# Will this change to a Trainium2 kernel pass its check?

The kernel runs 3 model parts in a row (vitl, musicgen, llama1b) on the 8 cores of one Trainium2 chip. It is written with Tile and Bass and kept as a source tree under src/, which a build step joins into one file. The check builds it, runs it in the instruction-level simulator with the race detector on, and compares the outputs with a reference. The source before the change passes.

## The change

~~~diff
--- a/src/common/stream.py
+++ b/src/common/stream.py
@@ -2,6 +2,7 @@
 from src.common.dims import P
 from src.common.order import whole
 SLOTS = 8
+RUN = 512
 class Weight:
     def __init__(self, step, cols):
         self.step, self.cols, self.by_index = step, cols, {}
@@ -36,7 +37,8 @@
                     s = self.n % SLOTS
                     if count[s]:
                         nc.sync.wait_ge(self.sem[s], 16 * count[s])
-                    nc.sync.dma_start(out=t[:], in_=view[:, i * step : (i + 1) * step, :]).then_inc(self.sem[s], 16)
+                    run = dict(max_dma_last_dim=RUN) if step == 1 else {}
+                    nc.sync.dma_start(out=t[:], in_=view[:, i * step : (i + 1) * step, :], **run).then_inc(self.sem[s], 16)
                     count[s] += 1
                     done[(self.sem[s], 16 * count[s])] = whole(t)
                     self.n += 1
--- a/src/schedule.py
+++ b/src/schedule.py
@@ -76,8 +76,6 @@
     musicgen.feed_forward(k)
     combine.run(k, tiles[11:])
     rows_out.store(k, 0)
-    k.stream.load(weights.LLAMA_ROWS, (k.go, 8))
-    k.stream.load(weights.LLAMA_GATE_UP, (k.go, 9))
 def llama_layer(k):
     with llama_rows.opened(k) as cc:
         llama_rows.run(k)
--- a/src/weights.py
+++ b/src/weights.py
@@ -1,17 +1,15 @@
 from src.llama1b.config import L as LLAMA
 from src.musicgen.config import L as MUSICGEN
 from src.vitl.config import L as VITL
-HEADS, OUT, FEED_FORWARD = (("w_q", 1), ("w_k", 1), ("w_v", 1)), ("w_o", 4), (("w_up", 2), ("w_down", 2))
+HEADS, OUT, FEED_FORWARD = (("w_q", 1), ("w_k", 1), ("w_v", 1)), ("w_o", 8), (("w_up", 8), ("w_down", 4))
 def named(layer, *entries):
     return tuple((layer + name, *rest) for name, *rest in entries)
 FIRST = named(VITL, *HEADS)
 START = named(VITL, OUT) + named(MUSICGEN, ("w_ck", 1), ("w_cv", 1)) + named(VITL, *FEED_FORWARD)
 VITL_OUT = named(MUSICGEN, *HEADS)
-VITL_FEED_FORWARD = named(MUSICGEN, OUT, ("w_cq", 4, 0, 1))
-VITL_FINISH = named(MUSICGEN, ("w_cq", 4, 1, 4))
-MUSICGEN_HEADS = named(MUSICGEN, ("w_co", 4), FEED_FORWARD[0])
-MUSICGEN_OUT = named(MUSICGEN, FEED_FORWARD[1]) + named(LLAMA, ("w_gate", 8), ("w_up", 8, 0, 2), ("w_up", 8, 4, 6))
-MUSICGEN_FEED_FORWARD = named(LLAMA, ("w_up", 8, 2, 4), ("w_up", 8, 6, 8), ("w_down", 8, 0, 1))
-LLAMA_ROWS = named(LLAMA, ("w_down", 8, 1, 4))
-LLAMA_GATE_UP = named(LLAMA, ("w_down", 8, 4, 8))
+VITL_FEED_FORWARD = named(MUSICGEN, OUT, ("w_cq", 8, 0, 2))
+VITL_FINISH = named(MUSICGEN, ("w_cq", 8, 2, 8))
+MUSICGEN_HEADS = named(MUSICGEN, ("w_co", 8), FEED_FORWARD[0])
+MUSICGEN_OUT = named(MUSICGEN, FEED_FORWARD[1]) + named(LLAMA, ("w_gate", 16), ("w_up", 16, 0, 4), ("w_up", 16, 8, 12))
+MUSICGEN_FEED_FORWARD = named(LLAMA, ("w_up", 16, 4, 8), ("w_up", 16, 12, 16), ("w_down", 8))
 
~~~

## Review

The diff changes the dma_start in src/common/stream.py, drops two load calls in src/schedule.py and raises numbers in the plans of src/weights.py. This look starts from the first hunk: how does load place a weight tile, wait on its semaphore slot, and record the completion that readers use?

~~~text
$ cat -n src/common/stream.py | sed -n '1,60p'
1	from src.common.arena import RING
2	from src.common.dims import P
3	from src.common.order import whole
4	SLOTS = 8
5	class Weight:
6	    def __init__(self, step, cols):
7	        self.step, self.cols, self.by_index = step, cols, {}
8	    @property
9	    def pieces(self):
10	        return [self.by_index[i] for i in sorted(self.by_index)]
11	    def piece(self, kt):
12	        return self.by_index[kt // self.step]
13	    def at(self, kt):
14	        return self.piece(kt)[:, kt % self.step, :]
15	class Stream:
16	    def __init__(self, k):
17	        self.k, self.at, self.n, self.w = k, 0, 0, {}
18	        self.sem = k.sems("stream", " ".join(f"s{i}" for i in range(SLOTS)))
19	    def load(self, plan, hold=None):
20	        nc, done, count = self.k.nc, {}, [0] * SLOTS
21	        with self.k.tc.tile_critical(name="stream", done=done):
22	            if hold is not None:
23	                nc.sync.wait_ge(*hold)
24	            for name, pieces, *some in plan:
25	                src = self.k.ins[name]
26	                kts, cols = src.shape[0] // P, src.shape[1]
27	                view = src.rearrange("(a p) c -> p a c", p=P)
28	                step = kts // pieces
29	                w = self.w.setdefault(name, Weight(step, cols))
30	                for i in range(*some or (0, pieces)):
31	                    size = step * cols * 2
32	                    if self.at + size > RING:
33	                        self.at = 0
34	                    t = self.k.arena.place(f"{name}_{i}", [P, step, cols], offset=self.k.arena.ring + self.at)
35	                    self.at += size
36	                    s = self.n % SLOTS
37	                    if count[s]:
38	                        nc.sync.wait_ge(self.sem[s], 16 * count[s])
39	                    nc.sync.dma_start(out=t[:], in_=view[:, i * step : (i + 1) * step, :]).then_inc(self.sem[s], 16)
40	                    count[s] += 1
41	                    done[(self.sem[s], 16 * count[s])] = whole(t)
42	                    self.n += 1
43	                    w.by_index[i] = t
~~~

Lines 31-35 place each piece at arena.ring plus a running offset that wraps at RING, lines 36-41 use eight semaphores with counts that restart at zero per load, and done maps each count to one tile. RING is imported from src/common/arena.py at line 1, and place is called on self.k.arena at line 34; what is RING, and does place register an overlap with earlier tiles?

~~~text
$ cat -n src/common/arena.py | sed -n '1,60p'
1	from src.common.dims import BF16, F32, P
2	BIG, MID, WIDE, RING = 12544, 9984, 8192, 132 * 1024
3	LIMIT = 207 * 1024
4	class Arena:
5	    def __init__(self, nc, base):
6	        self.nc, self.base = nc, base
7	        self.big = base
8	        self.mid = self.big + BIG
9	        self.wide = self.mid + MID
10	        self.ring = self.wide + WIDE
11	        self.at = self.ring + RING
12	    def place(self, name, shape, dtype=BF16, offset=None):
13	        size = 2 if dtype == BF16 else 4
14	        for n in shape[1:]:
15	            size *= n
16	        if offset is None:
17	            offset = self.at
18	            self.at += (size + 63) // 64 * 64
19	        assert max(self.at, offset + size) <= LIMIT, (name, self.at)
20	        return self.nc.alloc_sbuf_tensor_at(name, shape, dtype, offset=offset)
21	class Banks:
22	    def __init__(self, nc):
23	        self.t = [nc.alloc_psum_tensor(f"bank{i}", [P, 512], F32) for i in range(8)]
24	    def f(self, i):
25	        return self.t[i][:]
26	    def h(self, i):
27	        return self.t[i][:].bitcast(BF16)
~~~

This look follows the second hunk, which removes the loads held on k.go at 8 and 9 in src/schedule.py. Which stage issues each remaining load, and which stages consume the weights between the loads?

~~~text
$ cat -n src/schedule.py | sed -n '1,80p'
1	from src import weights
2	from src.common import affine, consts, heads, mlp, outproj, rownorm, rows_out, selfattn, vectors
3	from src.common.stream import Stream
4	from src.llama1b import combine, down, gate_up
5	from src.llama1b import plan as llama_plan
6	from src.llama1b import rows as llama_rows
7	from src.musicgen import blocks as musicgen
8	from src.musicgen import cross
9	from src.musicgen import plan as musicgen_plan
10	from src.musicgen import source
11	from src.vitl import blocks as vitl
12	from src.vitl import finish, inputs, norm_in
13	from src.vitl import plan as vitl_plan
14	def place(k):
15	    k.col, k.cols, k.vec_rows = {}, [], {}
16	    vitl_plan.place(k)
17	    rownorm.place(k)
18	    heads.place(k)
19	    selfattn.place(k)
20	    outproj.place(k)
21	    affine.place(k)
22	    mlp.place(k)
23	    finish.place(k)
24	    musicgen_plan.place(k)
25	    llama_plan.place(k)
26	    rows_out.place(k)
27	    k.stream = Stream(k)
28	    k.go, k.s_pool = k.sems("stream", "go pool")
29	def run(k):
30	    place(k)
31	    with k.tc.manual_schedule():
32	        start(k)
33	        vitl_layer(k)
34	        musicgen_layer(k)
35	        llama_layer(k)
36	def start(k):
37	    load = k.stream.load
38	    inputs.positions(k)
39	    load(weights.FIRST, (k.s_x[1], 16))
40	    vectors.load(k, vectors.FIRST, k.nc.scalar, k.stream.sem[7])
41	    consts.build(k)
42	    load(weights.START)
43	    vectors.load(k, vectors.REST, k.nc.gpsimd, k.s_pool)
44	    inputs.run(k)
45	    load(weights.VITL_OUT, (k.go, 2))
46	    load(weights.VITL_FEED_FORWARD, (k.go, 3))
47	    load(weights.VITL_FINISH, (k.go, 4))
48	    norm_in.run(k)
49	    vectors.turn(k, vectors.FIRST, 0)
50	    norm_in.gains(k)
51	def vitl_layer(k):
52	    vitl.attention(k)
53	    vectors.turn(k, vectors.REST, 4)
54	    source.run(k)
55	    vitl.feed_forward_gains(k)
56	    vitl.output(k)
57	    vitl.feed_forward(k)
58	    musicgen.head_gains(k)
59	    with vitl.opened_h(k) as cc:
60	        finish.run(k)
61	        vitl.gather_h(k, cc)
62	    rows_out.keep(k)
63	    k.stream.load(weights.MUSICGEN_HEADS, (k.go, 5))
64	def musicgen_layer(k):
65	    musicgen.attention(k)
66	    musicgen.query_gains(k)
67	    k.stream.load(weights.MUSICGEN_OUT, (k.go, 6))
68	    musicgen.output(k)
69	    cross.queries(k)
70	    k.stream.load(weights.MUSICGEN_FEED_FORWARD, (k.go, 7))
71	    cross.attend(k)
72	    musicgen.cross_output(k)
73	    musicgen.feed_forward_gains(k)
74	    tiles = [(name, kt) for name in ("w_gate", "w_up") for kt in range(8)]
75	    combine.run(k, tiles[:11])
76	    musicgen.feed_forward(k)
77	    combine.run(k, tiles[11:])
78	    rows_out.store(k, 0)
79	    k.stream.load(weights.LLAMA_ROWS, (k.go, 8))
80	    k.stream.load(weights.LLAMA_GATE_UP, (k.go, 9))
~~~

RING is 132*1024 bytes and place only checks LIMIT, so an overlap is not registered there; go counts 8 and 9 formerly held the w_down tail, and now count 7 holds all. Hazards: ring overlap, go count, row-length option, consumer piece indexing. What are the weight readers across src?

~~~text
$ grep -rnE 'w_(q|k|v|o|ck|cv|cq|co|up|down|gate)\b|stream\.w|\.pieces|\.piece\(|\.by_index|k\.go\b' src
src/main.py:7:    for name in ("vitl_w_q", "vitl_w_k", "vitl_w_v", "vitl_w_up", "musicgen_w_q", "musicgen_w_k", "musicgen_w_v", "musicgen_w_ck", "musicgen_w_cv",
src/main.py:8:                 "musicgen_w_up", "llama1b_w_gate", "llama1b_w_up", "llama1b_w_down"):
src/main.py:10:    for name in ("vitl_w_down", "musicgen_w_down"):
src/vitl/norm_in.py:33:                        mm.then_inc(k.go, 1)
src/vitl/blocks.py:28:        outproj.run(k, L + "out", k.stream.w[L + "w_o"], mix_lhs(k), [k.mixR, k.own, k.bias_rows], [k.own], k.bias_rows[0:1, :], (5, 14), True, ACT.Sigmoid)
src/vitl/blocks.py:31:    affine.fold(k, [L + "w_up"], (L + "g_m", L + "b_m"), k.hid_bias[0], vec(k, L + "b_up", 0, mlp.HT), (k.hid_bias[1], 1.702))
src/musicgen/cross.py:7:    nc, w, (clear, mm, out) = k.nc, k.stream.w[L + "w_cq"], k.s_mlp[:3]
src/musicgen/cross.py:8:    done = {(clear, 3): whole(k.cmix), (mm, 2): whole(*w.pieces, k.hOwn), (out, 1): whole(k.cq[0], k.banks.t[4]), (out, 2): whole(k.cq[1], k.banks.t[5], k.cq_bias)}
src/musicgen/source.py:7:    nc, w = k.nc, k.stream.w
src/musicgen/source.py:12:    done |= {(mm, 1): whole(k.memT, *w[L + "w_ck"].pieces, *w[L + "w_cv"].pieces), (out, 2): whole(k.ckvOwn, k.banks.t[6])}
src/musicgen/source.py:20:        for i, name in enumerate(("w_ck", "w_cv")):
src/musicgen/blocks.py:15:    affine.fold(k, [L + "w_q", L + "w_k", L + "w_v"], (L + "g_a", L + "b_a"), k.head_bias)
src/musicgen/blocks.py:26:    affine.fold(k, [L + "w_cq"], (L + "g_c", L + "b_c"), k.cq_bias)
src/musicgen/blocks.py:28:    outproj.run(k, L + "out", k.stream.w[L + "w_o"], common_blocks.mix_lhs(k), [k.mixR, k.hi], [k.hi], None, (5, 14), True, None)
src/musicgen/blocks.py:32:        outproj.run(k, L + "cross_out", k.stream.w[L + "w_co"], lhs, [k.cmix], [k.hi, k.lo], None, (0, 14), False, ACT.Gelu_apprx_tanh)
src/musicgen/blocks.py:35:    affine.fold(k, [L + "w_up"], (L + "g_m", L + "b_m"), k.hid_bias[0])
src/schedule.py:28:    k.go, k.s_pool = k.sems("stream", "go pool")
src/schedule.py:45:    load(weights.VITL_OUT, (k.go, 2))
src/schedule.py:46:    load(weights.VITL_FEED_FORWARD, (k.go, 3))
src/schedule.py:47:    load(weights.VITL_FINISH, (k.go, 4))
src/schedule.py:63:    k.stream.load(weights.MUSICGEN_HEADS, (k.go, 5))
src/schedule.py:67:    k.stream.load(weights.MUSICGEN_OUT, (k.go, 6))
src/schedule.py:70:    k.stream.load(weights.MUSICGEN_FEED_FORWARD, (k.go, 7))
src/schedule.py:74:    tiles = [(name, kt) for name in ("w_gate", "w_up") for kt in range(8)]
src/schedule.py:79:    k.stream.load(weights.LLAMA_ROWS, (k.go, 8))
src/schedule.py:80:    k.stream.load(weights.LLAMA_GATE_UP, (k.go, 9))
src/common/stream.py:7:        self.step, self.cols, self.by_index = step, cols, {}
src/common/stream.py:10:        return [self.by_index[i] for i in sorted(self.by_index)]
src/common/stream.py:12:        return self.by_index[kt // self.step]
src/common/stream.py:14:        return self.piece(kt)[:, kt % self.step, :]
src/common/stream.py:43:                    w.by_index[i] = t
src/common/mlp.py:21:    w_up, w_down = k.stream.w[layer + "w_up"], k.stream.w[layer + "w_down"]
src/common/mlp.py:22:    done = {(up, HT): whole(*w_up.pieces, *reads) + warm.spun(k), (hid, HT): whole(*banks.t[0:4], k.hid_bias[0]), (down, KT): whole(*w_down.pieces, k.hidT), (clear, PIECES): whole(*k.parts)}
src/common/mlp.py:33:            mm = nc.tensor.matmul(low[m], w_up.at(kt)[:, m * P : (m + 1) * P], rhs(kt), start=kt == 0, stop=kt == KT - 1)
src/common/mlp.py:35:                mm.then_inc(k.go, 1)
src/common/mlp.py:52:            mm = nc.tensor.matmul(high[n], w_down.at(m)[:, i * P : (i + 1) * P], k.hidT[:, m, :], start=m == 0, stop=m == HT - 1)
src/common/fold.py:15:                        one.then_inc(k.go, 1)
src/common/outproj.py:8:    done = {(rows, 1): whole(*w.pieces, *reads, *([k.ones] if bias is not None else []))}
src/common/outproj.py:17:                    one.then_inc(k.go, 1)
src/common/affine.py:9:    weights = [k.stream.w[n] for n in names]
(62 lines in all)
~~~

This look follows the import of P at src/common/stream.py line 2. Which lines set the dimensions that fix kts, cols and so each piece's size in the ring?

~~~text
$ grep -rnE '^ *[A-Z_, ]+ = .*|^[A-Za-z_]+ = ' src/common/dims.py
4:ACT = mybir.ActivationFunctionType
5:ALU = mybir.AluOpType
6:AXIS_X = mybir.AxisListType.X
7:CORES = 8
8:P = 128
9:TOK = 384
10:OWN = TOK // CORES
11:D = 1024
12:KT = D // P
13:HALF = 512
14:PAD = 64
15:EVERYONE = ("core_a", "core_b", "hbm")
~~~

KT is 8 and the go increments printed are norm_in.py:33, mlp.py:35, fold.py:15 and outproj.py:17, but the listing stopped short of 62 lines, so the llama1b readers are not shown. How does the llama1b file down.py read w_down, and which waits guard those reads?

~~~text
$ grep -rnE '^ *(def|with|for|if|return) |stream|w_gate|w_up|w_down|\bgo\b|then_inc|wait_ge|done|ring|arena|\.at\(|place\(' src/llama1b/down.py
5:def run(k):
6:    nc, w, (sliced, mm, out) = k.nc, k.stream.w[L + "w_down"], k.s_heads[:3]
8:    done = {(sliced, 1): whole(k.rawAll), (mm, 1): whole(*k.hidAll, *w.pieces, k.ident, k.raw), (out, 1): whole(k.lown, k.banks.t[6])}
9:    with k.tc.tile_critical(name="llama_down", done=done):
10:        nc.gpsimd.tensor_copy(k.raw[:].rearrange("p b (r t) -> p b r t", r=SENDERS), k.rawAll[:, :SENDERS, :].rearrange("p r (b t) -> p b r t", b=2)).then_inc(sliced, 1)
11:        nc.tensor.wait_ge(sliced, 1)
12:        for b in range(2):
14:        for g in range(PIECES):
15:            for r in range(8):
16:                for i in range(4):
18:                    one = nc.tensor.matmul(ps, k.hidAll[g][:, r, i * ROWS : (i + 1) * ROWS], w.at(8 * r + 4 * g + i), start=False, stop=last, skip_group_check=True)
19:        one.then_inc(mm, 1)
20:        nc.vector.wait_ge(mm, 1)
21:        nc.vector.tensor_copy(k.lown[:], ps).then_inc(out, 1)
22:def store(k):
23:    with exchange.opened(k, [k.lall[:]]) as cc:
~~~

This look follows the same truncated listing. Which further lines outside the printed ones, in the other files, take a weight tile from k.stream.w or place memory at an explicit ring offset?

~~~text
$ grep -rnE 'stream\.w\[.*(gate|up|down|w_)|for w in weights|w\.(at|step|cols|piece|pieces)\b|w_(gate|up|down|up|o)\.(at|pieces|piece|step)|arena\.ring|offset=|k\.go, 1|\bHT\b =|HT, |PIECES|FF =|weights\[' src
src/vitl/norm_in.py:33:                        mm.then_inc(k.go, 1)
src/vitl/plan.py:4:    k.xs = [ar.place(f"xs{t}", [P, D], offset=ar.big + 2 * D * t) for t in range(3)]
src/vitl/plan.py:5:    k.hT = [ar.place(f"hT{kt}", [P, TOK], offset=ar.big + 6144 + 768 * kt) for kt in range(KT)]
src/vitl/plan.py:7:    k.own = ar.place("own", [P, HALF], offset=ar.wide + 5120)
src/vitl/blocks.py:16:    for g in range(mlp.PIECES):
src/vitl/blocks.py:28:        outproj.run(k, L + "out", k.stream.w[L + "w_o"], mix_lhs(k), [k.mixR, k.own, k.bias_rows], [k.own], k.bias_rows[0:1, :], (5, 14), True, ACT.Sigmoid)
src/vitl/blocks.py:33:    with exchange.opened(k, [mlp.messages(k, g) for g in range(mlp.PIECES)]) as cc:
src/musicgen/cross.py:7:    nc, w, (clear, mm, out) = k.nc, k.stream.w[L + "w_cq"], k.s_mlp[:3]
src/musicgen/cross.py:8:    done = {(clear, 3): whole(k.cmix), (mm, 2): whole(*w.pieces, k.hOwn), (out, 1): whole(k.cq[0], k.banks.t[4]), (out, 2): whole(k.cq[1], k.banks.t[5], k.cq_bias)}
src/musicgen/cross.py:18:                    one = nc.tensor.matmul(ps[:, i, :], w.at(kt)[:, m * P : (m + 1) * P], k.hOwn[:, kt, :], start=kt == 0, stop=kt == KT - 1)
src/musicgen/plan.py:6:    k.mem, k.memT = ar.place("mem", [P, MT * P], offset=at), ar.place("memT", [P, MT, P], offset=at + 1536)
src/musicgen/plan.py:7:    k.ckvOwn = ar.place("ckvOwn", [P, 2, P], offset=at + 3072)
src/musicgen/plan.py:10:    k.cp, k.cpT = ar.place("cp", [P, 8, P], offset=at), ar.place("cpT", [P, 8, P], offset=at + 2048)
src/musicgen/plan.py:11:    k.cq = [ar.place(f"cq{g}", [P, KT // 2, PAD], offset=at + 4096 + 512 * g) for g in range(2)]
src/musicgen/plan.py:12:    k.cmix = ar.place("cmix", [P, KT, PAD], offset=at + 5120)
src/musicgen/blocks.py:28:    outproj.run(k, L + "out", k.stream.w[L + "w_o"], common_blocks.mix_lhs(k), [k.mixR, k.hi], [k.hi], None, (5, 14), True, None)
src/musicgen/blocks.py:32:        outproj.run(k, L + "cross_out", k.stream.w[L + "w_co"], lhs, [k.cmix], [k.hi, k.lo], None, (0, 14), False, ACT.Gelu_apprx_tanh)
src/musicgen/blocks.py:37:    with exchange.opened(k, [mlp.messages(k, g) for g in range(mlp.PIECES)]) as cc:
src/common/selfattn.py:8:    k.prob = [ar.place(f"prob{i}", [P, TOK], offset=at + 2304 + 768 * i) for i in range(3)]
src/common/selfattn.py:9:    k.probT = ar.place("probT", [P, 2, TILES, TOK], offset=at + 4608)
src/common/selfattn.py:10:    k.mixT = ar.place("mixT", [P, TOK], offset=at + 9216)
src/common/arena.py:12:    def place(self, name, shape, dtype=BF16, offset=None):
src/common/arena.py:20:        return self.nc.alloc_sbuf_tensor_at(name, shape, dtype, offset=offset)
src/common/rows_out.py:6:    k.rows_sent = k.arena.place("rows_sent", [P, HALF], offset=k.arena.wide + 6144)
src/common/stream.py:34:                    t = self.k.arena.place(f"{name}_{i}", [P, step, cols], offset=self.k.arena.ring + self.at)
src/common/mlp.py:4:HT = 4
src/common/mlp.py:5:PIECES = 2
src/common/mlp.py:9:    k.sig = [ar.place(f"sig{i}", [P, TOK], F32, offset=ar.mid + 1536 * i) for i in range(2)]
src/common/mlp.py:10:    k.hidT = ar.place("hidT", [P, HT, TOK], offset=ar.mid + 3072)
src/common/mlp.py:11:    k.part = [ar.place(f"part{g}", [P, 8, 4 * OWN], offset=ar.big + 3072 * g) for g in range(PIECES)]
src/common/mlp.py:12:    k.parts = [ar.place(f"parts{g}", [P, 8 * 4 * OWN + PAD - OWN], offset=ar.big + 6144 + 3136 * g) for g in range(PIECES)]
src/common/mlp.py:21:    w_up, w_down = k.stream.w[layer + "w_up"], k.stream.w[layer + "w_down"]
src/common/mlp.py:22:    done = {(up, HT): whole(*w_up.pieces, *reads) + warm.spun(k), (hid, HT): whole(*banks.t[0:4], k.hid_bias[0]), (down, KT): whole(*w_down.pieces, k.hidT), (clear, PIECES): whole(*k.parts)}
src/common/mlp.py:23:    for g in range(PIECES):
src/common/mlp.py:24:        done[(even, 2 * g + 2)] = whole(k.part[g], *(banks.t[4:7] if g == PIECES - 1 else []))
src/common/mlp.py:25:        done[(odd, 2 * g + 2)] = whole(k.part[g], *(banks.t[0:7] if g == PIECES - 1 else []))
src/common/mlp.py:33:            mm = nc.tensor.matmul(low[m], w_up.at(kt)[:, m * P : (m + 1) * P], rhs(kt), start=kt == 0, stop=kt == KT - 1)
src/common/mlp.py:35:                mm.then_inc(k.go, 1)
src/common/mlp.py:52:            mm = nc.tensor.matmul(high[n], w_down.at(m)[:, i * P : (i + 1) * P], k.hidT[:, m, :], start=m == 0, stop=m == HT - 1)
src/common/mlp.py:56:        for g in range(PIECES):
(75 lines in all)
~~~

Llama's down reads w.at(8r+4g+i), so kts is 64 in llama1b w_down, read by nc.tensor in down.py:18. The input shapes were not shown. The open question from the first hunk: where is max_dma_last_dim defined in lib?

~~~text
$ grep -rnE 'max_dma_last_dim|max_last_dim' lib/concourse
(library or docs, not printed)
~~~

In lib/concourse the option occurs only as stubs (bass_primitives_rust.pyi:410, bass_core_rust.pyi:749, mybir.pyi:508 and 530), which did not settle its effect. Stream.load restarts count at zero per critical while n goes on, so slots now meet other pieces. What do the docs say of tile_critical, done and the option?

~~~text
$ grep -rnE 'done=|`done`|max_dma_last_dim|MAX_DMA_LAST_DIM|semaphores? .*(clear|reset|zero)|(clear|reset)s? .*semaphore|last dim' docs
(library or docs, not printed)
~~~

The docs grep pointed to docs/trainium-docs/programming-models/02-tile.md lines 118-175: values in done count from a section's entry, so the slot counts restart safely; the option did not appear. Open hazard: w_down now overwrites ring memory at go 7. Does section entry itself wait for the old tenants' readers?

~~~text
$ cat -n docs/trainium-docs/programming-models/02-tile.md | sed -n '116,176p'
(library or docs, not printed)
~~~

Lines 153-157 of 02-tile.md: in a section with done=, Tile holds a body instruction back behind preceding uses of the tensors it touches; tensors that alloc_sbuf_tensor_at put on shared bytes under different names count as aliases, ordered at the body's edges (not those for which the kernel builds its own SBTensorHandle); for a listed semaphore Tile raises the body's own wait_ge values by the count reached when the section begins. The ring pieces have names of their own, so overwriting bytes with earlier readers is ordered. Open: later readers of reused ring bytes, and combine's use of step. Where do llama1b files place tiles, and how do they index weight pieces?

~~~text
$ grep -rnE 'place\(|\b(at|L|F|ar|COLS|ROWS) ?,? ?.*= |\.at\(|stream|piece|by_index|^def run|tensor_(add|sub|tensor|copy|scalar)|tile_critical|done = ' src/llama1b
src/llama1b/down.py:5:def run(k):
src/llama1b/down.py:6:    nc, w, (sliced, mm, out) = k.nc, k.stream.w[L + "w_down"], k.s_heads[:3]
src/llama1b/down.py:8:    done = {(sliced, 1): whole(k.rawAll), (mm, 1): whole(*k.hidAll, *w.pieces, k.ident, k.raw), (out, 1): whole(k.lown, k.banks.t[6])}
src/llama1b/down.py:9:    with k.tc.tile_critical(name="llama_down", done=done):
src/llama1b/down.py:10:        nc.gpsimd.tensor_copy(k.raw[:].rearrange("p b (r t) -> p b r t", r=SENDERS), k.rawAll[:, :SENDERS, :].rearrange("p r (b t) -> p b r t", b=2)).then_inc(sliced, 1)
src/llama1b/down.py:18:                    one = nc.tensor.matmul(ps, k.hidAll[g][:, r, i * ROWS : (i + 1) * ROWS], w.at(8 * r + 4 * g + i), start=False, stop=last, skip_group_check=True)
src/llama1b/down.py:21:        nc.vector.tensor_copy(k.lown[:], ps).then_inc(out, 1)
src/llama1b/config.py:1:L = "llama1b_"
src/llama1b/config.py:3:ROWS = 96
src/llama1b/rows.py:5:def run(k):
src/llama1b/rows.py:9:    done = {(ready, 1): whole(*k.parts, k.lo), (hi, 1): whole(k.hi), (st, 6): whole(k.st6, k.swap), (root, 2): whole(k.eps_rms)}
src/llama1b/rows.py:12:    with k.tc.tile_critical(name="llama_rows", done=done):
src/llama1b/rows.py:22:        v.scalar_tensor_tensor(column(2), column(0), column(0), column(1), ALU.mult, ALU.add).then_inc(st, 1)
src/llama1b/rows.py:24:        v.tensor_copy(k.swap[:PAD, 0:1], k.stats[PAD:, 2:3]).then_inc(st, 1)
src/llama1b/rows.py:25:        v.tensor_copy(k.swap[PAD:, 0:1], k.stats[:PAD, 2:3]).then_inc(st, 1)
src/llama1b/rows.py:27:        v.tensor_tensor(column(3), column(2), k.swap[:, 0:1], ALU.add).then_inc(st, 1)
src/llama1b/rows.py:35:        v.tensor_scalar(k.hn[:], y, k.root[:], None, ALU.mult).then_inc(scaled, 1)
src/llama1b/rows.py:45:            v.tensor_copy(k.uOwn[:, 4 * c : 4 * c + 4, :], odd(0, c)).then_inc(out, 1)
src/llama1b/rows.py:49:                at = 4 * twice + 2 * c
src/llama1b/rows.py:50:                v.tensor_copy(k.rawOwn[:, at : at + 2, :].rearrange("p s (b t) -> p (s b) t", b=2), odd(1, c)).then_inc(raw, 1)
src/llama1b/plan.py:3:def place(k):
src/llama1b/plan.py:4:    ar = k.arena
src/llama1b/plan.py:5:    k.uOwn = ar.place("uOwn", [P, KT, MINE])
src/llama1b/plan.py:6:    k.rawOwn = ar.place("rawOwn", [P, 8, 2 * MINE])
src/llama1b/plan.py:7:    at = ar.mid
src/llama1b/plan.py:8:    k.uAll = ar.place("uAll", [P, 8, KT, MINE], offset=at)
src/llama1b/plan.py:9:    k.rawAll = ar.place("rawAll", [P, 8, 2 * MINE], offset=at + 3072)
src/llama1b/plan.py:10:    k.raw = ar.place("raw", [P, 2, ROWS], offset=at + 3840)
src/llama1b/plan.py:11:    k.silu = [ar.place(f"silu{i}", [P, 2, ROWS], F32, offset=at + 4224 + 768 * i) for i in range(2)]
src/llama1b/plan.py:12:    k.hid = [ar.place(f"hid{g}", [P, 4 * ROWS], offset=at + 5760 + 768 * g) for g in range(PIECES)]
src/llama1b/plan.py:13:    k.hidAll = [ar.place(f"hidAll{g}", [P, 8, 4 * ROWS], offset=ar.big + 6144 * g) for g in range(PIECES)]
src/llama1b/plan.py:14:    k.lown = ar.place("lown", [ROWS, OUT], offset=ar.wide)
src/llama1b/plan.py:15:    k.lall = ar.place("lall", [ROWS, 8, OUT])
src/llama1b/combine.py:5:def run(k, tiles):
src/llama1b/combine.py:7:    weights = {name: k.stream.w[L + name] for name, _ in tiles}
src/llama1b/combine.py:8:    pieces = {id(p): p for name, kt in tiles for p in (weights[name].piece(kt), weights[name].piece(KT + kt))}
src/llama1b/combine.py:9:    done = {(scaled, len(tiles)): whole(k.cols[1]), (added, len(tiles)): whole(k.cols[1], *pieces.values())}
src/llama1b/combine.py:10:    with k.tc.tile_critical(name="llama_combine", done=done):
src/llama1b/combine.py:12:            first, second = weights[name].at(kt), weights[name].at(KT + kt)
src/llama1b/combine.py:15:            nc.vector.scalar_tensor_tensor(first, first, vec(k, L + "g_m", kt), second, ALU.mult, ALU.add).then_inc(added, 1)
(47 lines in all)
~~~

combine.py:8 and 12 index pieces through piece(kt) and at(kt), so combine does not depend on the old step, and llama1b/plan.py places tiles at mid, big, wide or ar.at, which do not lie in the ring. Open: other ring tenants, and affine and outproj. Which lines there name the ring or walk pieces, kt or step?

~~~text
$ grep -rnE '\.ring\b|\bat = |\.step\b|\.at\(|\.pieces|\.piece\(|by_index|\bOUT\b.* = [0-9A-Z]|for .* in .*weights|hold\b' src
src/musicgen/cross.py:8:    done = {(clear, 3): whole(k.cmix), (mm, 2): whole(*w.pieces, k.hOwn), (out, 1): whole(k.cq[0], k.banks.t[4]), (out, 2): whole(k.cq[1], k.banks.t[5], k.cq_bias)}
src/musicgen/cross.py:18:                    one = nc.tensor.matmul(ps[:, i, :], w.at(kt)[:, m * P : (m + 1) * P], k.hOwn[:, kt, :], start=kt == 0, stop=kt == KT - 1)
src/musicgen/source.py:12:    done |= {(mm, 1): whole(k.memT, *w[L + "w_ck"].pieces, *w[L + "w_cv"].pieces), (out, 2): whole(k.ckvOwn, k.banks.t[6])}
src/musicgen/source.py:22:                a, b = w[L + name].at(kt), k.memT[:, kt, :]
src/musicgen/plan.py:5:    at = ar.wide
src/musicgen/plan.py:9:    at = ar.mid
src/common/selfattn.py:7:    ar, at = k.arena, k.arena.mid
src/common/arena.py:10:        self.ring = self.wide + WIDE
src/common/arena.py:11:        self.at = self.ring + RING
src/common/stream.py:7:        self.step, self.cols, self.by_index = step, cols, {}
src/common/stream.py:10:        return [self.by_index[i] for i in sorted(self.by_index)]
src/common/stream.py:12:        return self.by_index[kt // self.step]
src/common/stream.py:14:        return self.piece(kt)[:, kt % self.step, :]
src/common/stream.py:19:    def load(self, plan, hold=None):
src/common/stream.py:22:            if hold is not None:
src/common/stream.py:23:                nc.sync.wait_ge(*hold)
src/common/stream.py:33:                        self.at = 0
src/common/stream.py:34:                    t = self.k.arena.place(f"{name}_{i}", [P, step, cols], offset=self.k.arena.ring + self.at)
src/common/stream.py:43:                    w.by_index[i] = t
src/common/mlp.py:22:    done = {(up, HT): whole(*w_up.pieces, *reads) + warm.spun(k), (hid, HT): whole(*banks.t[0:4], k.hid_bias[0]), (down, KT): whole(*w_down.pieces, k.hidT), (clear, PIECES): whole(*k.parts)}
src/common/mlp.py:33:            mm = nc.tensor.matmul(low[m], w_up.at(kt)[:, m * P : (m + 1) * P], rhs(kt), start=kt == 0, stop=kt == KT - 1)
src/common/mlp.py:52:            mm = nc.tensor.matmul(high[n], w_down.at(m)[:, i * P : (i + 1) * P], k.hidT[:, m, :], start=m == 0, stop=m == HT - 1)
src/common/mlp.py:70:            g, at = tile(ORDER[n])
src/common/vectors.py:18:        at = 0
src/common/vectors.py:34:    own, at = k.col[name]
src/common/fold.py:11:                    at = (r * 4 + 2 * c + j % 2) * OWN
src/common/outproj.py:8:    done = {(rows, 1): whole(*w.pieces, *reads, *([k.ones] if bias is not None else []))}
src/common/outproj.py:15:                one = nc.tensor.matmul(y[PAD * c : PAD * (c + 1), :], lhs(kt), w.at(kt)[:, HALF * c : HALF * (c + 1)], start=False, stop=kt == KT - 1)
src/common/affine.py:10:    tiles = [(w, m) for w in weights for m in range(w.cols // P)]
src/common/affine.py:13:    done = {(mm, 1): whole(k.cols16), (scaled, KT * len(weights)): whole(*(p for w in weights for p in w.pieces)), (made, 1): whole(k.banks.t[BANK])}
src/common/affine.py:19:                one = nc.tensor.matmul(ps[:, i : i + 1], w.at(kt)[:, m * P : (m + 1) * P], vec(k, bias, kt, 1, k.cols16), start=kt == 0, stop=kt == KT - 1)
src/common/affine.py:26:        for w in weights:
src/common/affine.py:28:                nc.vector.tensor_scalar(w.at(kt), w.at(kt), vec(k, gain, kt), None, ALU.mult).then_inc(scaled, 1)
src/common/heads.py:6:    ar, at = k.arena, k.arena.mid
src/common/heads.py:14:    done = {(mm, 3): whole(*reads, *(p for n in names for p in w[n].pieces)) + (warm.spun(k) if spins else [])}
src/common/heads.py:20:                one = nc.tensor.matmul(banks[i], w[names[i]].at(kt), rhs(kt), start=kt == 0, stop=kt == KT - 1)
src/common/heads.py:27:                one = nc.tensor.matmul(banks[2][:, t * P : (t + 1) * P], lhs(kt, t), w[names[2]].at(kt), start=kt == 0, stop=kt == KT - 1)
src/common/rownorm.py:20:        at = bias.base_partition()
src/build.py:85:        at = f"{path_of(self.name)}:{getattr(n, 'lineno', 0)}"
src/llama1b/down.py:8:    done = {(sliced, 1): whole(k.rawAll), (mm, 1): whole(*k.hidAll, *w.pieces, k.ident, k.raw), (out, 1): whole(k.lown, k.banks.t[6])}
(48 lines in all)
~~~

The listings so far showed the ring offset named at arena.py:10-11 and stream.py:34, and weight indexing in affine, outproj, heads, mlp, cross, combine and down through at, piece or pieces. They do not settle max_dma_last_dim, the exact go increments or w_down's cols, which stay open. Does the changed kernel pass the check?

## Verdict

1. The change uses smaller pieces, sets max_dma_last_dim to 512 where step is 1, and loads all of Llama's w_down behind go 7 instead of partly behind 8 and 9.
2. Ring overwrite: formerly go 8 and 9 delayed the tail of w_down. Now the load at schedule.py:70 holds it. The tiles are placed by alloc_sbuf_tensor_at (arena.py:20) under different names, and at the edges of a section with done= Tile orders accesses to such aliases on shared bytes, except for a tensor for which the kernel builds its own SBTensorHandle (02-tile.md:154). Output and cross queries stand before it at lines 68-69. Later tenants w_co, w_up and w_down were placed before w_down in ring order; that they do not overlap rests on likely column counts, so this is open but light.
3. Other tenants: stream.py:34 is the line that places in the ring; llama1b/plan.py uses mid, big, wide or ar.at.
4. Slot counts: each load restarts at zero, and for a semaphore listed in done= Tile raises the body's own wait_ge values by the count reached when the section begins, and an increment by the body is held back while the preceding section's count is still short (02-tile.md:157). Reuse inside a load waits at stream.py:36-38.
5. Indexing: combine.py:8-12, affine.py:19-28, outproj.py:15, mlp.py:33-52 and down.py:18 go through at or piece, which follow step. tiles[:11] needs up rows 0-2 and 8-10, covered by ranges 0-4 and 8-12.
6. Order: holds 2-7 and their places are unchanged, so no new wait on a later go appears.
7. The heaviest open risk is max_dma_last_dim; it likely just splits descriptors under one completion count. The kernel likely passes.

Forecast: passes.

## The check

~~~text
tile_stack_vitl_musicgen_llama1b.py: 38 modules, 1184 lines
Relative error of output 0 in the simulator: 3.787e-03
Relative error of output 1 in the simulator: 5.770e-03
Relative error of output 2 in the simulator: 6.746e-03
1 passed
~~~

## What the pass rests on

The changed kernel passed with errors up to 6.746e-03. Smaller pieces make START 22 pieces on eight slots instead of 10, so the slot wait at stream.py:37-38, which the first look printed, is now used more. Does the kernel fail, and under which detector's name, when that one wait is removed?

The wait in Stream.load keeps a slot's second DMA of one load from being issued before its first has finished. done maps 16 * count to one tile, so that value must mean that this tile has arrived. Without the wait, two DMAs on one slot may be in flight together, and their partial increments can together reach 16 before the first tile is whole.

~~~diff
--- a/src/common/stream.py
+++ b/src/common/stream.py
@@ -35,8 +35,6 @@
                     t = self.k.arena.place(f"{name}_{i}", [P, step, cols], offset=self.k.arena.ring + self.at)
                     self.at += size
                     s = self.n % SLOTS
-                    if count[s]:
-                        nc.sync.wait_ge(self.sem[s], 16 * count[s])
                     run = dict(max_dma_last_dim=RUN) if step == 1 else {}
                     nc.sync.dma_start(out=t[:], in_=view[:, i * step : (i + 1) * step, :], **run).then_inc(self.sem[s], 16)
                     count[s] += 1
~~~

The build likely succeeds and the run fails with SemaphoreRace on a stream slot semaphore, because a wait for an earlier piece can be met by increments of a later DMA on the same slot.

~~~text
tile_stack_vitl_musicgen_llama1b.py: 38 modules, 1182 lines
E   concourse.bass_interp.WorkerRaceCondition: Worker process crashed during simulation: 1 (exit code 1), 2 (exit code 1), 3 (exit code 1), 4 (exit code 1), 5 (exit code 1), 6 (exit code 1), 7 (exit code 1), 8 (exit code 1)
E   Worker 1 raised bass_rust.SemaphoreRace: PE (I-6312) waits for semaphore $139 stream_s3 >= 32, which can be met by SP (I-230) (incremented it to 16), SP (I-246) (incremented it to 32) and also by SP (I-246) (incremented it to 32), SP (I-262) (incremented it to 48): on hardware the wait may pass after either.
E   (The other workers' errors are in this exception's `raised`, and on stderr.)
1 failed
~~~

## Why

The change raises START in src/weights.py from 10 pieces to 22, while src/common/stream.py keeps eight slot semaphores. Before Stream.load puts another DMA of the same load on a slot, nc.sync waits for that slot's count, so each value in done stands for one tile. With only that wait removed, the changed kernel failed with SemaphoreRace: PE's wait for stream_s3 >= 32 could be met by the SP increments to 16 and 32, or by those to 32 and 48. With the wait it passed. The runs do not isolate llama1b_w_down behind go 7, its reuse of ring memory, or max_dma_last_dim.

In these runs, where one Stream.load put several DMAs on a slot semaphore, the kernel passed with the wait between them and raced without it.

Read before the verdict: src/common/stream.py:1-60, src/common/arena.py:1-60, src/schedule.py:1-80, docs/trainium-docs/programming-models/02-tile.md:116-176.
